# Will this change to a Trainium2 kernel pass its check?

The kernel runs 3 model parts in a row (loftr, wavlm, wan) on the 8 cores of one Trainium2 chip. It is written with Tile and Bass and kept as a source tree under src/, which a build step joins into one file. The check builds it, runs it in the instruction-level simulator with the race detector on, and compares the outputs with a reference. The source before the change passes.

## The change

~~~diff
--- a/src/common/vectors.py
+++ b/src/common/vectors.py
@@ -1,14 +1,17 @@
 from src.common.arena import Buf
 from src.common.types import BF16, F32
 from src.loftr.config import COLUMN_VECTORS as LOFTR
+from src.loftr.config import OWN_VECTORS
 from src.wan.config import COLUMN_VECTORS as WAN
 from src.wavlm.config import COLUMN_VECTORS as WAVLM
-BANKS = {"first": LOFTR, "later": WAVLM + WAN}
+BANKS = {"first": LOFTR, "own": OWN_VECTORS, "later": WAVLM + WAN}
 SIZES = {name: sum(e[1] for e in entries) for name, entries in BANKS.items()}
 BUFS = [
-    Buf("vec.rows_first", (128,), BF16, "start", "start"),
+    Buf("vec.rows_first", (128,), BF16, "start", "loftr.qkv"),
+    Buf("vec.rows_own", (128,), BF16, "start", "loftr.qkv"),
     Buf("vec.rows_later", (128,), BF16, "start", "loftr.down"),
     Buf("vec.cols_first", (SIZES["first"],), F32, "start", "loftr.up"),
+    Buf("vec.cols_own", (SIZES["own"],), F32, "start", "loftr.up"),
     Buf("vec.cols_later", (SIZES["later"],), F32, "start", "wan.end"),
 ]
 class Vectors:
--- a/src/loftr/attention.py
+++ b/src/loftr/attention.py
@@ -56,60 +56,61 @@
         root = k.sbuf("loftr.root")[:, 0 : (hi - lo) * PART].rearrange("p (t m) -> p t m", m=PART)
         k.nc.scalar.activation(root, total, ACT.Ln, bias=k.consts.value(FLOOR))
         k.nc.scalar.activation(root, root, ACT.Exp, scale=-1.0)
-        out = self.mix[:].rearrange("p s (j t) -> p t (s j)", t=TILES)[:, lo:hi, :]
-        k.nc.vector.tensor_tensor(out, mix, root, ALU.mult)
+        out = self.mix[:].rearrange("p s (t j) -> p t s j", t=TILES)[:, lo:hi, :, :]
+        k.nc.vector.tensor_tensor(out, *(x.rearrange("p t (s j) -> p t s j", s=8) for x in (mix, root)), ALU.mult)
 def heads(k):
     q = Qkv(k)
-    dve, pool = k.nc.vector, k.nc.gpsimd
     q.moments(0)
     q.moments(1)
-    q.roots(0)
+    q.roots(0, 1)
+    k.vectors.turn("first")
+    q.moments(2)
+    q.roots(2)
+    q.scalar_moments(3)
+    q.normalize(0)
+    q.normalize(1)
+    q.turn(0)
+    q.moments(4)
+    q.roots(4)
+    q.columns(0)
+    q.normalize(2)
+    q.normalize(3)
+    q.normalize(4)
+    q.project(0, "k")
+    q.turn(1)
+    q.project(0, "qv")
     biases(k)
-    q.moments(2)
-    q.normalize(0, dve)
-    q.normalize(1, pool)
-    q.turn(0)
-    q.moments(3)
-    q.roots(1)
-    q.columns(0)
-    q.normalize(2, dve)
-    q.normalize(3, pool)
-    q.moments(4)
-    q.roots(2)
-    q.project(0)
-    q.turn(1)
     q.exponents(0, "k")
     q.exponents(0, "q")
-    q.normalize(4, dve)
     q.turn(2)
     q.store(0, "k")
     q.store(0, "q")
-    q.values(0)
     k.live["loftr.heads"] = q
 def attend(k):
     q, a = k.live["loftr.heads"], Attention(k)
     q.columns(1)
+    q.values(0)
     q.columns(2)
     a.key_rows(0)
     a.scores(0)
     q.project(1)
+    q.exponents(1, "k")
+    q.exponents(1, "q")
     a.states(0)
     q.project(2)
-    q.exponents(1, "k")
-    q.exponents(1, "q")
     q.store(1, "k")
     q.store(1, "q")
     q.values(1)
     a.values(0)
     a.key_rows(1)
     a.scores(1)
-    a.divide(0)
     q.exponents(2, "k")
     q.exponents(2, "q")
+    a.states(1)
+    a.divide(0)
     q.store(2, "k")
     q.store(2, "q")
     q.values(2)
-    a.states(1)
     a.values(1)
     a.scores(2)
     a.states(2)
--- a/src/loftr/config.py
+++ b/src/loftr/config.py
@@ -7,9 +7,10 @@
 EPS = 1e-5
 FLOOR = 1e-6
 COLUMN_VECTORS = (
-    ("loftr_g_a", 6, 128, None), ("loftr_b_a", 6, 128, None), ("loftr_b_q", 1, 128, own_heads), ("loftr_b_k", 1, 128, own_heads),
+    ("loftr_g_a", 6, 128, None), ("loftr_b_a", 6, 128, None),
     ("loftr_g_m", 6, 128, None), ("loftr_b_m", 6, 128, None), ("loftr_b_mup", 12, 128, None),
 )
+OWN_VECTORS = (("loftr_b_q", 1, 128, own_heads), ("loftr_b_k", 1, 128, own_heads))
 ROW_BIASES = ("b_o", "b_mdown")
 SHARDS = {}
 
--- a/src/loftr/load.py
+++ b/src/loftr/load.py
@@ -1,7 +1,7 @@
 from src.common.consts import causal_table
 from src.common.own import own_heads, own_tokens
 from src.common.stream import Load
-from src.common.types import PART
+from src.common.types import CHUNK, PART
 from src.loftr.config import ROW_BIASES, TILES
 LOADS = [
     *(Load(f"loftr.w_{name}", own=128) for name in "kqv"), Load("loftr.w_o"), Load("loftr.w_mup:0"), Load("loftr.w_mup:1"),
@@ -14,16 +14,17 @@
 def rows(k, batch):
     k.live["loftr.x"] = x = k.sbuf("loftr.x")
     for i in range(TILES):
-        batch.add(x, x[i::TILES, :], k.ins["loftr_x"][own_tokens(k.pids[batch.queue], i), :])
+        batch.add(x, x[CHUNK * i : CHUNK * i + CHUNK, :], k.ins["loftr_x"][own_tokens(k.pids[batch.queue], i), :])
 def small(k, batch):
     nc, t = k.nc, k.live
     t["loftr.rows"], t["loftr.causal"] = rows, mask = k.sbuf("loftr.rows"), k.sbuf("loftr.causal")
     nc.gpsimd.memset(rows[0:3, :], 0.0)
     for i, name in enumerate(ROW_BIASES):
         batch.add(rows, rows[i : i + 1, :], k.ins["loftr_" + name].rearrange("(o c) -> o c", o=1))
-    own = k.ins["loftr_b_v"].rearrange("(o c) -> o c", o=1)[:, own_heads(k.pids[batch.queue], 128)]
-    batch.add(rows, rows[2:3, 0:128], own)
     batch.add(mask, mask[:], nc.inline_tensor(causal_table(), name="loftr_causal")[:, :])
     t["loftr.v"] = v = k.sbuf("loftr.v")
     nc.gpsimd.memset(v[:], 1.0)
+def own(k, batch):
+    rows = k.live["loftr.rows"]
+    batch.add(rows, rows[2:3, 0:128], k.ins["loftr_b_v"].rearrange("(o c) -> o c", o=1)[:, own_heads(k.pids[batch.queue], 128)])
 
--- a/src/loftr/mlp.py
+++ b/src/loftr/mlp.py
@@ -1,4 +1,4 @@
-from src.common.exchange import ROWS, SLOTS
+from src.common.exchange import SLOTS
 from src.common.linear import accumulate, row_bias
 from src.common.norm import layer_stats, normalize
 from src.common.transpose import columns_with_gain, rows_to_columns
@@ -54,10 +54,10 @@
         for i in range(3):
             at = slice(384 * n + i * 128, 384 * n + (i + 1) * 128)
             nc.tensor.transpose(ps[:, i, :], y[:, at], k.consts.ident[0:TOKENS, 0:TOKENS])
-        of_block, out = (x.rearrange("p k (j t) -> p k j t", j=16) for x in (ps[:], yT[:, 3 * n : 3 * n + 3, :]))
-        nc.vector.tensor_copy(out, of_block[:, :, :, 0:4])
+        of_block = ps[:].rearrange("p k (t j) -> p k j t", j=16)[:, :, :, 0:4]
+        nc.vector.tensor_copy(yT[:, 3 * n : 3 * n + 3, :].rearrange("p k (j t) -> p k j t", j=16), of_block)
     k.exchange.send(0, SLOTS, yT[:].rearrange("p k t -> p (k t)"))
-    k.exchange.send(1, ROWS, y[:], sizes=dict(t=5, j=16))
+    k.exchange.send(1, dict(repeat="R (t j) c -> S (R j) t c"), y[:], sizes=dict(t=5, j=16))
     k.exchange.close()
 def output(k):
     k.nc.sync.dma_start(out=k.outs[0].rearrange("(t p) c -> p t c", p=128), in_=k.live["loftr.y_all"][:])
--- a/src/loftr/plan.py
+++ b/src/loftr/plan.py
@@ -12,6 +12,7 @@
     Buf("loftr.causal", (128,), BF16, "start", "loftr.attn"),
     Buf("loftr.x_all", (D,), BF16, "start", "loftr.attn", bufs=TILES),
     Buf("loftr.x", (D,), BF16, "start", "loftr.out", rows=TOKENS),
+    Buf("loftr.junk", (D,), BF16, "loftr.qkv", "loftr.qkv"),
     Buf("loftr.hT", (6, TILES * PART), BF16, "loftr.qkv", "loftr.attn"),
     Buf("loftr.e", (256,), F32, "loftr.qkv", "loftr.attn", bufs=4),
     Buf("loftr.qT", (TILES * PART,), BF16, "loftr.qkv", "loftr.attn"),
--- a/src/loftr/qkv.py
+++ b/src/loftr/qkv.py
@@ -20,13 +20,23 @@
         for n in range(2):
             nc.vector.bn_stats(raw[:, n, :], self.x[i][:, D // 2 * n : D // 2 * (n + 1)])
         nc.vector.bn_aggr(self.stat[g][0][:, i % 2, :], raw[:])
-    def roots(self, g):
-        n = GROUPS[g][1] - GROUPS[g][0]
-        mv, rstd = self.stat[g]
-        inverse_root(self.k, rstd[:, 0:n], mv[:, 0:n, 1], EPS)
-    def normalize(self, i, engine):
+    def roots(self, *tiles):
+        mv, rstd = self.stat[tiles[0] // 2]
+        at = slice(tiles[0] % 2, tiles[-1] % 2 + 1)
+        inverse_root(self.k, rstd[:, at], mv[:, at, 1], EPS)
+    def scalar_moments(self, i):
+        k, nc, x, junk = self.k, self.k.nc, self.x[i][:], self.k.sbuf("loftr.junk")
         mv, rstd = self.stat[i // 2]
-        normalize(self.k, self.x[i][:], self.x[i][:], mv[:, i % 2, 0:1], rstd[:, i % 2 : i % 2 + 1], engine)
+        mean, root = mv[:, i % 2, 0:1], rstd[:, i % 2 : i % 2 + 1]
+        sums, minus = k.small("loftr_sums", [128, 2]), k.small("loftr_minus", [128, 1])
+        nc.scalar.activation(junk[:], x, ACT.Copy, accum_out=sums[:, 0:1])
+        nc.scalar.activation(minus[:], sums[:, 0:1], ACT.Copy, scale=-1.0 / D)
+        nc.scalar.activation(mean, sums[:, 0:1], ACT.Copy, scale=1.0 / D)
+        nc.scalar.activation(junk[:], x, ACT.Square, bias=minus[:], accum_out=sums[:, 1:2])
+        inverse_root(k, root, sums[:, 1:2], EPS, 1.0 / D)
+    def normalize(self, i):
+        mv, rstd = self.stat[i // 2]
+        normalize(self.k, self.x[i][:], self.x[i][:], mv[:, i % 2, 0:1], rstd[:, i % 2 : i % 2 + 1])
     def turn(self, g):
         k, (lo, hi) = self.k, GROUPS[g]
         self.banks[g] = banks = [k.psum([128, 3, (hi - lo) * PART], BF16) for _ in range(2)]
@@ -44,17 +54,19 @@
                     nc.vector.tensor_scalar(out, bank[:, n, :], gain[:, at], bias[:, at], op0=ALU.mult, op1=ALU.add)
                 else:
                     nc.scalar.activation(out, bank[:, n, :], ACT.Identity, bias=bias[:, at], scale=gain[:, at])
-    def project(self, g):
+    def project(self, g, names="kqv"):
         k, nc, t, (lo, hi) = self.k, self.k.nc, self.k.live, GROUPS[g]
-        if hi - lo == 1:
-            bank = k.psum([128, 3, PART])
-            views = bank[:, 0, :], bank[:, 1, :], bank[:, 2:3, :]
-        else:
-            views = k.psum([128, (hi - lo) * PART])[:], k.psum([128, (hi - lo) * PART])[:], k.psum([128, hi - lo, PART])[:]
-        self.ps |= {(g, name): view for name, view in zip("kqv", views)}
-        for name in "kq":
-            accumulate(nc, self.ps[g, name], [(t["loftr.w_" + name][:, f, :], self.hT[:, f, span(g)]) for f in range(6)])
-        for i in range(lo, hi):
+        if "k" in names:
+            if hi - lo == 1:
+                bank = k.psum([128, 3, PART])
+                views = bank[:, 0, :], bank[:, 1, :], bank[:, 2:3, :]
+            else:
+                views = k.psum([128, (hi - lo) * PART])[:], k.psum([128, (hi - lo) * PART])[:], k.psum([128, hi - lo, PART])[:]
+            self.ps |= {(g, name): view for name, view in zip("kqv", views)}
+        for name in names:
+            if name != "v":
+                accumulate(nc, self.ps[g, name], [(t["loftr.w_" + name][:, f, :], self.hT[:, f, span(g)]) for f in range(6)])
+        for i in range(lo, hi) if "v" in names else ():
             pairs = [(self.hT[:, f, i * PART : (i + 1) * PART], t["loftr.w_v"][:, f, :]) for f in range(6)]
             accumulate(nc, self.ps[g, "v"][:, i - lo, :], [row_bias(k, t["loftr.rows"], 3, 2, 0, 128, PART), *pairs])
     def exponents(self, g, name):
@@ -69,7 +81,7 @@
         out = self.k.live["loftr.v"][:, GROUPS[g][0] : GROUPS[g][1], :, 0:64]
         self.k.nc.scalar.copy(out, self.ps.pop((g, "v")).rearrange("p t (h c) -> p t h c", h=2))
 def biases(k):
-    k.vectors.turn("first")
+    k.vectors.turn("own")
     one = k.small("loftr_b1", [128, 2])
     k.live["loftr.b1"] = [one[:, 0:1], one[:, 1:2]]
     for n, name in enumerate("kq"):
--- a/src/schedule.py
+++ b/src/schedule.py
@@ -15,9 +15,9 @@
 LOGS, EXPS, GELU = "natural_log_exp_and_others", "exp_and_others", "gelu_apprx_tanh_and_others"
 WORK = {
     "start": (
-        loftr_load.tokens, batch("first", "scalar", ident, vectors_of("first"), loftr_load.small),
-        tables(LOGS), load("loftr.w_k", "loftr.w_q", "loftr.w_v"), batch("rows", "sync", loftr_load.rows),
-        load("loftr.w_o", "loftr.w_mup:0", "loftr.w_mup:1"),
+        loftr_load.tokens, tables(LOGS), batch("first", "scalar", ident, vectors_of("first"), loftr_load.small),
+        load("loftr.w_k"), batch("own", "sync", vectors_of("own"), loftr_load.own), load("loftr.w_q", "loftr.w_v", "loftr.w_o"),
+        batch("rows", "sync", loftr_load.rows), load("loftr.w_mup:0", "loftr.w_mup:1"),
         batch("later", "sync", vectors_of("later"), wavlm_load.small, other_tables, wan_load.small, wavlm_load.positions),
         opened("loftr.mix"), fill(4),
     ),
--- a/src/wavlm/out.py
+++ b/src/wavlm/out.py
@@ -8,7 +8,7 @@
     k.live["wavlm.x"] = x = k.sbuf("wavlm.x")
     for h, _ in halves.HALVES:
         for t in range(4):
-            k.nc.sync.dma_start(out=x[64 * h + t : 64 * h + 64 : 4, :], in_=k.live["loftr.y"][t::5, HALF * h : HALF * (h + 1)])
+            k.nc.sync.dma_start(out=x[64 * h + t : 64 * h + 64 : 4, :], in_=k.live["loftr.y"][16 * t : 16 * t + 16, HALF * h : HALF * (h + 1)])
 def out_projection(k):
     nc, t = k.nc, k.live
     t["wavlm.z"], t["wavlm.xn"] = z, xn = k.sbuf("wavlm.z"), k.sbuf("wavlm.xn")
~~~

## Review

The diff adds the bank "own" with the tiles vec.rows_own and vec.cols_own to src/common/vectors.py, and lets vec.rows_first live on to loftr.qkv. This read follows that hunk: how does the class Vectors load, turn and look up a bank, and which PSUM tile and engines does a turn use?

~~~text
$ cat -n src/common/vectors.py | sed -n '1,60p'
1	from src.common.arena import Buf
2	from src.common.types import BF16, F32
3	from src.loftr.config import COLUMN_VECTORS as LOFTR
4	from src.wan.config import COLUMN_VECTORS as WAN
5	from src.wavlm.config import COLUMN_VECTORS as WAVLM
6	BANKS = {"first": LOFTR, "later": WAVLM + WAN}
7	SIZES = {name: sum(e[1] for e in entries) for name, entries in BANKS.items()}
8	BUFS = [
9	    Buf("vec.rows_first", (128,), BF16, "start", "start"),
10	    Buf("vec.rows_later", (128,), BF16, "start", "loftr.down"),
11	    Buf("vec.cols_first", (SIZES["first"],), F32, "start", "loftr.up"),
12	    Buf("vec.cols_later", (SIZES["later"],), F32, "start", "wan.end"),
13	]
14	class Vectors:
15	    def __init__(self, k):
16	        self.k, self.at, self.banks = k, {}, {}
17	    def add(self, bank, batch):
18	        k = self.k
19	        self.banks[bank] = rows, cols = k.sbuf("vec.rows_" + bank), k.sbuf("vec.cols_" + bank)
20	        k.nc.vector.memset(rows[:], 0.0)
21	        at = 0
22	        for name, n, width, own in BANKS[bank]:
23	            src = k.ins[name]
24	            if len(src.shape) == 2:
25	                src = src.rearrange("o c -> (o c)")
26	            src = src.rearrange("(r p) -> r p", p=width)
27	            if own:
28	                src = src[own(k.pids[batch.queue], n), :]
29	            batch.add(rows, rows[at : at + n, 0:width], src)
30	            while name in self.at:
31	                name += "+"
32	            self.at[name] = (cols, at, n)
33	            at += n
34	    def turn(self, bank):
35	        nc, (rows, cols) = self.k.nc, self.banks.pop(bank)
36	        ps = self.k.psum([128, 128], BF16)
37	        nc.tensor.transpose(ps[:], rows[:], self.k.consts.ident)
38	        nc.vector.tensor_copy(cols[:], ps[:, 0 : SIZES[bank]])
39	    def tile(self, name):
40	        return self.at[name][0]
41	    def __getitem__(self, name):
42	        cols, at, n = self.at[name]
43	        return cols[:, at : at + n]
~~~

Lines 17 to 43 answer it: add takes both tiles from k.sbuf, clears the rows and loads them per entry; turn transposes the rows on nc.tensor into a k.psum tile and copies it by nc.vector. Buf, imported on line 1, carries the first and last stage of each buffer. From that import: how does src/common/arena.py place buffers by first and last stage, and what happens when stages overlap?

~~~text
$ cat -n src/common/arena.py | sed -n '1,80p'
1	import re
2	from dataclasses import dataclass
3	from src.common.stages import at
4	from src.common.types import F32, PART
5	SBUF_BYTES = 209_000
6	BANK = 2048
7	@dataclass(frozen=True)
8	class Buf:
9	    name: str
10	    shape: tuple
11	    dtype: object
12	    first: str
13	    last: str
14	    bufs: int = 1
15	    rows: int = PART
16	    @property
17	    def bytes(self):
18	        n = 4 if self.dtype == F32 else 2
19	        for d in self.shape:
20	            n *= d
21	        return -(-n // 32) * 32
22	    def meets(self, other):
23	        return at(self.first) <= at(other.last) and at(other.first) <= at(self.last)
24	def place(bufs):
25	    placed = []
26	    for b in sorted(bufs, key=lambda b: (-b.bytes * b.bufs, b.name)):
27	        size, low = b.bytes * b.bufs, 0
28	        for start, end, _ in sorted((s, e, o.name) for s, e, o in placed if b.meets(o)):
29	            if start - low >= size:
30	                break
31	            low = max(low, end)
32	        placed.append((low, low + size, b))
33	    top = max(e for _, e, _ in placed)
34	    assert top <= SBUF_BYTES, f"the plan needs {top} bytes of a partition"
35	    return {b.name: s for s, _, b in placed}, top
36	class Live(dict):
37	    def __init__(self, bufs):
38	        super().__init__()
39	        self.bufs, self.stage = bufs, "start"
40	    def __getitem__(self, name):
41	        b = self.bufs.get(name)
42	        assert b is None or at(b.first) <= at(self.stage) <= at(b.last), f"{name} in {self.stage}: planned for {b.first} ... {b.last}"
43	        return super().__getitem__(name)
44	class Arena:
45	    def __init__(self, tc, pool, psum, bufs):
46	        self.tc, self.pool, self.banks = tc, pool, psum
47	        self.bufs = {b.name: b for b in bufs}
48	        assert len(self.bufs) == len(bufs), "two buffers of one name"
49	        self.offsets, self.top = place(bufs)
50	        self.live = Live(self.bufs)
51	    def sbuf(self, name, rows=None):
52	        b = self.bufs[name]
53	        assert at(b.first) <= at(self.live.stage) <= at(b.last), f"{name} taken in {self.live.stage}: planned for {b.first} ... {b.last}"
54	        shape = [rows or b.rows, *b.shape]
55	        return self.pool.tile(shape, b.dtype, name=re.sub(r"\W", "_", name), tag=name, bufs=b.bufs, offset=self.offsets[name])
56	    def psum(self, shape, dtype=F32, kind="one"):
57	        return self.banks.tile(shape, dtype, name="ps_" + kind, tag=kind, **KINDS[kind])
58	KINDS = {"one": dict(offset=0, bufs=7), "warm": dict(offset=7 * BANK, bufs=1)}
~~~

Lines 22 to 35 place byte ranges first-fit by stage overlap, and lines 56 to 58 give kind "one" seven PSUM slots. Hazards so far: slot reuse while k, q or v projections wait, SBUF total with loftr.junk, changed token order, sync-queue order. From the qkv hunk: which step reads each projection bank last, and what do turn, columns and moments touch?

~~~text
$ cat -n src/loftr/qkv.py | sed -n '1,80p'
1	from src.common.linear import accumulate, row_bias
2	from src.common.norm import inverse_root, normalize
3	from src.common.types import ACT, ALU, BF16, PART
4	from src.loftr.config import D, EPS
5	GROUPS = ((0, 2), (2, 4), (4, 5))
6	def span(g):
7	    lo, hi = GROUPS[g]
8	    return slice(lo * PART, hi * PART)
9	class Qkv:
10	    def __init__(self, k):
11	        t = k.live
12	        self.k, self.x, self.hT = k, t["loftr.x_all"], k.sbuf("loftr.hT")
13	        t["loftr.qT"], t["loftr.kT"] = k.sbuf("loftr.qT"), k.sbuf("loftr.kT")
14	        self.stat, self.banks, self.ps, self.e = {}, {}, {}, {}
15	    def moments(self, i):
16	        k, nc, g = self.k, self.k.nc, i // 2
17	        if i % 2 == 0:
18	            self.stat[g] = k.small("loftr_mv", [128, 2, nc.vector.BN_AGGR_DIM]), k.small("loftr_rstd", [128, 2])
19	        raw = k.small("loftr_raw", [128, 2, nc.vector.BN_STATS_DIM])
20	        for n in range(2):
21	            nc.vector.bn_stats(raw[:, n, :], self.x[i][:, D // 2 * n : D // 2 * (n + 1)])
22	        nc.vector.bn_aggr(self.stat[g][0][:, i % 2, :], raw[:])
23	    def roots(self, g):
24	        n = GROUPS[g][1] - GROUPS[g][0]
25	        mv, rstd = self.stat[g]
26	        inverse_root(self.k, rstd[:, 0:n], mv[:, 0:n, 1], EPS)
27	    def normalize(self, i, engine):
28	        mv, rstd = self.stat[i // 2]
29	        normalize(self.k, self.x[i][:], self.x[i][:], mv[:, i % 2, 0:1], rstd[:, i % 2 : i % 2 + 1], engine)
30	    def turn(self, g):
31	        k, (lo, hi) = self.k, GROUPS[g]
32	        self.banks[g] = banks = [k.psum([128, 3, (hi - lo) * PART], BF16) for _ in range(2)]
33	        for i in range(lo, hi):
34	            at = slice((i - lo) * PART, (i - lo + 1) * PART)
35	            for f in range(6):
36	                k.nc.tensor.transpose(banks[f // 3][:, f % 3, at], self.x[i][:, f * 128 : (f + 1) * 128], k.consts.ident)
37	    def columns(self, g):
38	        k, nc = self.k, self.k.nc
39	        gain, bias = k.vectors["loftr_g_a"], k.vectors["loftr_b_a"]
40	        for b, bank in enumerate(self.banks.pop(g)):
41	            for n in range(3):
42	                at, out = slice(3 * b + n, 3 * b + n + 1), self.hT[:, 3 * b + n, span(g)]
43	                if b == 1:
44	                    nc.vector.tensor_scalar(out, bank[:, n, :], gain[:, at], bias[:, at], op0=ALU.mult, op1=ALU.add)
45	                else:
46	                    nc.scalar.activation(out, bank[:, n, :], ACT.Identity, bias=bias[:, at], scale=gain[:, at])
47	    def project(self, g):
48	        k, nc, t, (lo, hi) = self.k, self.k.nc, self.k.live, GROUPS[g]
49	        if hi - lo == 1:
50	            bank = k.psum([128, 3, PART])
51	            views = bank[:, 0, :], bank[:, 1, :], bank[:, 2:3, :]
52	        else:
53	            views = k.psum([128, (hi - lo) * PART])[:], k.psum([128, (hi - lo) * PART])[:], k.psum([128, hi - lo, PART])[:]
54	        self.ps |= {(g, name): view for name, view in zip("kqv", views)}
55	        for name in "kq":
56	            accumulate(nc, self.ps[g, name], [(t["loftr.w_" + name][:, f, :], self.hT[:, f, span(g)]) for f in range(6)])
57	        for i in range(lo, hi):
58	            pairs = [(self.hT[:, f, i * PART : (i + 1) * PART], t["loftr.w_v"][:, f, :]) for f in range(6)]
59	            accumulate(nc, self.ps[g, "v"][:, i - lo, :], [row_bias(k, t["loftr.rows"], 3, 2, 0, 128, PART), *pairs])
60	    def exponents(self, g, name):
61	        nc, ps = self.k.nc, self.ps[g, name]
62	        self.e[g, name] = e = self.k.sbuf("loftr.e")[:, 0 : ps.shape[1]]
63	        nc.vector.tensor_scalar(e, ps, self.k.vectors["loftr_b_" + name], 0.0, op0=ALU.add, op1=ALU.min)
64	        nc.scalar.activation(e, e, ACT.Exp)
65	    def store(self, g, name):
66	        out, one = self.k.live[f"loftr.{name}T"][:, span(g)], self.k.live["loftr.b1"]["kq".index(name)]
67	        self.k.nc.vector.scalar_tensor_tensor(out, self.ps.pop((g, name)), one, self.e.pop((g, name)), op0=ALU.add, op1=ALU.max)
68	    def values(self, g):
69	        out = self.k.live["loftr.v"][:, GROUPS[g][0] : GROUPS[g][1], :, 0:64]
70	        self.k.nc.scalar.copy(out, self.ps.pop((g, "v")).rearrange("p t (h c) -> p t h c", h=2))
71	def biases(k):
72	    k.vectors.turn("first")
73	    one = k.small("loftr_b1", [128, 2])
74	    k.live["loftr.b1"] = [one[:, 0:1], one[:, 1:2]]
75	    for n, name in enumerate("kq"):
76	        k.nc.vector.tensor_scalar_add(one[:, n : n + 1], k.vectors["loftr_b_" + name], 1.0)
~~~

Lines 60 to 70 answer its first part: exponents reads a k or q bank, store pops and reads it last, values pops v on nc.scalar. In the diff heads then asks slots in order: first, turn 0 twice, project three, turn 1 twice, own, turn 2 twice, before store(0). From arena line 57: how does the pool in lib choose a slot and release it?

~~~text
$ grep -rnE 'def (tile|tile_pool|release|_release|alloc|_alloc|acquire|rotate|pop_slot|_pick)\w*\(|\b(deadlock|Deadlock)|accum_out: ' lib/concourse
(library or docs, not printed)
~~~

The hits shown were mainly signatures and deadlock reporting; they did not show the slot rule. The same question remains for the docs: in what order are slots of a tag reused, when is a slot freed, and does accum_out overwrite?

~~~text
$ grep -rnE 'bufs=|\bslots?\b.*(free|releas|wait|reus|rotat|turn|last|next|order)|accum_out|accumulator.*(overwrit|zero|reset)|in order of (request|issue)' docs
(library or docs, not printed)
~~~

The docs pointed to 02-tile.md line 48, overlapping hand-placed tiles get waits on first write, line 206, under Manual schedule, the compile ends in a deadlock where the slot that an instruction waits for is freed by nothing but later work on its own engine, and line 224, slots come from a free pool. Accumulator overwriting was not shown. From arena lines 24 to 35: which buffers overlap loftr.junk, vec.rows_first and vec.rows_own, and can the top exceed 209000?

~~~text
$ grep -rnE 'Buf\(|STAGES|"[a-z]+\.qkv",.*"[a-z]+\.attn"|^(D|TILES|TOKENS|CHUNK|PART|HALF) *=|^D, ' src
src/wan/config.py:2:D, HALF = 1536, 768
src/wan/config.py:3:TILES = 12
src/wan/config.py:5:TOKENS = 64
src/wan/plan.py:5:    Buf("wan.w_mod/b", (TILES, 768), BF16, "wavlm.mlp", "wan.attn"),
src/wan/plan.py:6:    Buf("wan.w_mod/a", (TILES, 384), BF16, "wavlm.qkv", "wavlm.gather"),
src/wan/plan.py:7:    Buf("wan.w_ck", (TILES, 256), BF16, "wavlm.qkv", "wan.values"),
src/wan/plan.py:8:    Buf("wan.w_cv", (TILES, 256), BF16, "wavlm.gather", "wan.attn"),
src/wan/plan.py:9:    Buf("wan.w_q", (TILES, 256), BF16, "wavlm.attn", "wan.values"),
src/wan/plan.py:10:    Buf("wan.w_k", (TILES, 256), BF16, "wavlm.attn", "wan.values"),
src/wan/plan.py:11:    Buf("wan.w_v", (TILES, 256), BF16, "wavlm.gather", "wan.v"),
src/wan/plan.py:12:    Buf("wan.w_o:0", (6, D), BF16, "wan.mod", "wan.out"),
src/wan/plan.py:13:    Buf("wan.w_o:1", (6, D), BF16, "wan.x", "wan.out"),
src/wan/plan.py:14:    Buf("wan.w_cq:0", (6, D), BF16, "wan.qk", "wan.queries"),
src/wan/plan.py:15:    Buf("wan.w_cq:1", (6, D), BF16, "wan.qk", "wan.queries"),
src/wan/plan.py:16:    Buf("wan.w_co:0", (6, D), BF16, "wan.gates", "wan.crossout"),
src/wan/plan.py:17:    Buf("wan.w_co:1", (6, D), BF16, "wan.gates", "wan.crossout"),
src/wan/plan.py:18:    Buf("wan.w_up", (TILES, HIDDEN), BF16, "wan.gates", "wan.up"),
src/wan/plan.py:19:    Buf("wan.w_down", (HTILES, D), BF16, "wan.gates", "wan.down"),
src/wan/plan.py:22:    Buf("wan.rows", (D,), BF16, "start", "wan.reduce"),
src/wan/plan.py:23:    Buf("wan.cos_in", (4, 64), BF16, "start", "loftr.down"),
src/wan/plan.py:24:    Buf("wan.sin_in", (4, 64), BF16, "start", "loftr.down"),
src/wan/plan.py:25:    Buf("wan.twice", (4, 64, 2), BF16, "start", "loftr.down", bufs=2),
src/wan/plan.py:26:    Buf("wan.cosT", (512,), BF16, "loftr.qkv", "wan.rope"),
src/wan/plan.py:27:    Buf("wan.sinT", (512,), BF16, "loftr.qkv", "wan.rope"),
src/wan/plan.py:28:    Buf("wan.mem", (2, D), BF16, "wavlm.qkv", "wan.values"),
src/wan/plan.py:29:    Buf("wan.memT", (TILES, MEMORY), BF16, "wavlm.attn", "wan.attn"),
src/wan/plan.py:30:    Buf("wan.silu", (TILES,), BF16, "wavlm.attn", "wan.values"),
src/wan/plan.py:31:    Buf("wan.mod_own/b", (6,), F32, "wan.values", "wan.queries"),
src/wan/plan.py:32:    Buf("wan.mod/b", (48,), F32, "wan.x", "wan.reduce"),
src/wan/plan.py:33:    Buf("wan.mod_own/a", (3,), F32, "wavlm.attn", "wan.mod"),
src/wan/plan.py:34:    Buf("wan.mod/a", (24,), F32, "wavlm.attn", "wan.reduce"),
src/wan/plan.py:35:    Buf("wan.gate2", (HALF,), F32, "wan.gates", "wan.out"),
src/wan/plan.py:36:    Buf("wan.gate5", (HALF,), F32, "wan.gates", "wan.reduce"),
src/wan/plan.py:37:    Buf("wan.ck", (2, MEMORY), BF16, "wavlm.gather", "wan.crossout"),
src/wan/plan.py:38:    Buf("wan.cv", (2, 256), BF16, "wan.memory", "wan.crossout"),
src/wan/plan.py:39:    Buf("wan.csq", (2, MEMORY), BF16, "wavlm.gather", "wan.values"),
src/wan/plan.py:40:    Buf("wan.cstat", (MEMORY,), F32, "wavlm.gather", "wan.attn"),
src/wan/plan.py:41:    Buf("wan.cstat_all", (MEMORY,), F32, "wavlm.mlp", "wan.attn"),
src/wan/plan.py:42:    Buf("wan.crk", (MEMORY,), F32, "wan.v", "wan.attn"),
src/wan/plan.py:43:    Buf("wan.ck_all", (8, 2, MEMORY), BF16, "wan.x", "wan.cross"),
(179 lines in all)
~~~

The 40 lines shown, of 179, come from src/wan alone; they do not show the buffers of loftr and wavlm that lie beside loftr.junk, so the top stays open. From the attention.py hunk, which also moves values(0), states and divide: do the PSUM tiles live at each step of heads and attend fit seven slots, and is each read before its slot must be reused?

~~~text
$ cat -n src/loftr/attention.py | sed -n '1,80p'
1	from src.common.exchange import SWAP_COLUMNS
2	from src.common.types import ACT, ALU, BF16, PART
3	from src.loftr.config import FLOOR, TILES
4	from src.loftr.qkv import GROUPS, Qkv, biases
5	HEADS = ((0, slice(0, 64)), (1, slice(64, 128)))
6	def tile(i):
7	    return slice(i * PART, (i + 1) * PART)
8	class Attention:
9	    def __init__(self, k):
10	        t = k.live
11	        self.k, self.q, self.keys, self.v = k, t["loftr.qT"], t["loftr.kT"], t["loftr.v"]
12	        self.rows, self.s, self.mix = k.sbuf("loftr.k_rows"), k.sbuf("loftr.s"), k.sbuf("loftr.mix")
13	        self.state, self.ps = {}, {}
14	    def scores(self, g):
15	        k, nc, (lo, hi) = self.k, self.k.nc, GROUPS[g]
16	        banks = [k.psum([128, hi - lo, 128]) for _ in HEADS]
17	        for i in range(lo, hi):
18	            for h, p in HEADS:
19	                nc.tensor.matmul(banks[h][:, i - lo, :], self.keys[p, tile(i)], self.q[p, tile(i)], start=True, stop=True)
20	        mask = k.live["loftr.causal"][:].unsqueeze(1).to_broadcast([128, hi - lo, 128])
21	        for h, _ in HEADS:
22	            nc.vector.tensor_tensor(self.s[:, h, lo:hi, :], banks[h][:], mask, ALU.mult)
23	    def key_rows(self, g):
24	        k, lo, hi = self.k, GROUPS[g][0], min(GROUPS[g][1], TILES - 1)
25	        if lo < hi:
26	            ps = k.psum([128, hi - lo, 128], BF16)
27	            for i in range(lo, hi):
28	                k.nc.tensor.transpose(ps[:, i - lo, :], self.keys[:, tile(i)], k.consts.ident)
29	            k.nc.scalar.copy(self.rows[:, lo:hi, :], ps[:])
30	    def states(self, g):
31	        k, lo, hi = self.k, max(GROUPS[g][0], 1), GROUPS[g][1]
32	        ps = k.psum([128, hi - lo, 65])
33	        for j in range(hi - 1):
34	            first = max(lo, j + 1)
35	            for h, p in HEADS:
36	                v = self.v[:, j, h, :].unsqueeze(1).to_broadcast([128, hi - first, 65])
37	                k.nc.tensor.matmul(ps[p, first - lo :, :], self.rows[:, j, p], v, start=j == 0, stop=j == hi - 2, skip_group_check=True)
38	        state = k.sbuf("loftr.state")
39	        k.nc.scalar.copy(state[:, 0 : hi - lo, :], ps[:])
40	        self.state |= {i: state[:, i - lo, :] for i in range(lo, hi)}
41	    def values(self, g):
42	        k, nc, (lo, hi) = self.k, self.k.nc, GROUPS[g]
43	        bank = k.psum([128, 2, hi - lo, 128])
44	        self.ps[g] = mix, total = bank[:, 0, :, :], bank[:, 1, :, :]
45	        for i in range(lo, hi):
46	            for h, p in HEADS:
47	                s, flags = self.s[:, h, i, :], dict(stop=i == 0, skip_group_check=True)
48	                nc.tensor.matmul(mix[p, i - lo, :], self.v[:, i, h, 0:64], s, start=i == lo, **flags)
49	                nc.tensor.matmul(total[p, i - lo, :], k.consts.ones[:, 0:64], s, start=False, **flags)
50	            for h, p in HEADS if i else ():
51	                q, flags = self.q[p, tile(i)], dict(start=False, stop=True, skip_group_check=True)
52	                nc.tensor.matmul(mix[p, i - lo, :], self.state[i][p, 0:64], q, **flags)
53	                nc.tensor.matmul(total[p, i - lo, :], self.state[i][p, 64:65].to_broadcast([64, 64]), q, **flags)
54	    def divide(self, g):
55	        k, (lo, hi), (mix, total) = self.k, GROUPS[g], self.ps.pop(g)
56	        root = k.sbuf("loftr.root")[:, 0 : (hi - lo) * PART].rearrange("p (t m) -> p t m", m=PART)
57	        k.nc.scalar.activation(root, total, ACT.Ln, bias=k.consts.value(FLOOR))
58	        k.nc.scalar.activation(root, root, ACT.Exp, scale=-1.0)
59	        out = self.mix[:].rearrange("p s (j t) -> p t (s j)", t=TILES)[:, lo:hi, :]
60	        k.nc.vector.tensor_tensor(out, mix, root, ALU.mult)
61	def heads(k):
62	    q = Qkv(k)
63	    dve, pool = k.nc.vector, k.nc.gpsimd
64	    q.moments(0)
65	    q.moments(1)
66	    q.roots(0)
67	    biases(k)
68	    q.moments(2)
69	    q.normalize(0, dve)
70	    q.normalize(1, pool)
71	    q.turn(0)
72	    q.moments(3)
73	    q.roots(1)
74	    q.columns(0)
75	    q.normalize(2, dve)
76	    q.normalize(3, pool)
77	    q.moments(4)
78	    q.roots(2)
79	    q.project(0)
80	    q.turn(1)
~~~

By qkv.py, the order in the diff and lines 14 to 60, heads peaks at project three, turn 1 two, turn 2 two, seven with own freed by its nc.vector copy. So in heads PE needs no slot freed by later PE work. From the diff's names: where are inverse_root, normalize, small, own_tokens, batch, SLOTS, ROWS and CHUNK defined, and how?

~~~text
$ grep -rnE 'repeat|ROWS\b|SLOTS\b|SWAP_COLUMNS|CHUNK\b|def (small|own_|inverse_root|normalize|batch|add\b|close|flush)|class (Batch|Load|Own)|self\.smalls?\b|sizes' src/common
src/common/norm.py:2:def inverse_root(k, out, x, eps, scale=1.0):
src/common/norm.py:18:def normalize(k, out, x, mean, rstd, engine=None):
src/common/halves.py:3:ROWS = 64
src/common/halves.py:38:    return view.unsqueeze(3).to_broadcast([128, n, 2, ROWS])
src/common/stream.py:9:class Load:
src/common/stream.py:15:class Batch:
src/common/stream.py:18:    def add(self, tile, out, src):
src/common/consts.py:4:from src.common.types import BF16, CHUNK, F32, PART
src/common/consts.py:24:        fold[p, t, 4 * (p % CHUNK) + t] = 1
src/common/steps.py:9:def batch(name, queue, *adders, gate=""):
src/common/steps.py:18:def close(k):
src/common/vectors.py:17:    def add(self, bank, batch):
src/common/own.py:2:from src.common.types import CHUNK, PART
src/common/own.py:4:def own_heads(pid, n):
src/common/own.py:6:def own_share(pid, n, first=0):
src/common/own.py:8:def own_rows(first):
src/common/own.py:10:def own_tokens(pid, tile):
src/common/own.py:11:    return bass.ds(pid * CHUNK + tile * PART, CHUNK)
src/common/exchange.py:20:    def close(self):
src/common/exchange.py:26:SLOTS = dict(repeat="R p c -> S p R c")
src/common/exchange.py:27:ROWS = dict(repeat="R (j t) c -> S (R j) t c")
src/common/exchange.py:28:SWAP_COLUMNS = dict(rearrange="R p S c -> S p R c")
src/common/exchange.py:29:SWAP_ROWS = dict(rearrange="R (S j) t c -> S (R j) t c")
src/common/types.py:9:CHUNK = 16
src/common/kernel.py:30:    def small(self, name, shape, dtype=F32):
src/common/kernel.py:37:    def batch(self, queue, name):
~~~

The definitions are named: own.py line 11 gives tile times PART plus pid times CHUNK, exchange.py line 27 orders ROWS as j then t, and the diff reverses that. The result lines do not show how repeat is carried out. From exchange.py line 27: can a pattern whose (R j) group is no longer one stride be built and moved, and into which layout?

~~~text
$ cat -n src/common/exchange.py | sed -n '1,80p'
1	from src.common.types import CORES
2	GROUP = [list(range(CORES))]
3	class Exchange:
4	    def __init__(self, k, buffers):
5	        self.k, self.buffers = k, buffers
6	        self.arrived = {}
7	        self.open_name = None
8	    def open(self, name, stream=None):
9	        k = self.k
10	        for b in self.buffers[name]:
11	            k.live[b] = k.sbuf(b)
12	        outs = [k.live[b][:] for b in self.buffers[name]]
13	        self.open_name, self.block = name, k.tc.collective(replica_groups=GROUP, shared_outs=outs, sems=len(outs), stream=stream)
14	        self.cc, self.turn = self.block.__enter__(), 0
15	        self.incs = [0] * len(outs)
16	    def send(self, buf, form, src, dst=None, **more):
17	        name = self.buffers[self.open_name][buf]
18	        dst = self.k.live[name][:] if dst is None else dst
19	        self.incs[buf] += self.cc.remote_dma_broadcast_einops(dst, src, remote_sem=self.cc.sems[buf], **form, **more)
20	    def close(self):
21	        for sem, inc, name in zip(self.cc.sems, self.incs, self.buffers[self.open_name]):
22	            wait = self.cc.wait_inc(sem, inc, acquire=[self.k.live[name][:]])
23	            self.arrived.setdefault(self.open_name, wait)
24	        self.block.__exit__(None, None, None)
25	        self.open_name = None
26	SLOTS = dict(repeat="R p c -> S p R c")
27	ROWS = dict(repeat="R (j t) c -> S (R j) t c")
28	SWAP_COLUMNS = dict(rearrange="R p S c -> S p R c")
29	SWAP_ROWS = dict(rearrange="R (S j) t c -> S (R j) t c")
~~~

Lines 18 to 22 answer in part: the form is passed to remote_dma_broadcast_einops with sizes, and the increments it returns are the ones close hands to wait_inc; whether the library accepts the new pattern was not shown. From stream.py line 15, found with the diff's batch: how does Batch guard loftr.rows when two batches on scalar and sync both write it?

~~~text
$ cat -n src/common/stream.py | sed -n '1,70p'
1	import re
2	from dataclasses import dataclass
3	from src.common.order import after
4	from src.common.own import own_heads, own_share
5	from src.common.types import PART
6	RING = 8
7	PIECE = 1536
8	@dataclass(frozen=True)
9	class Load:
10	    buf: str
11	    own: int = 0
12	    share: tuple = ()
13	    rows: int = PART
14	    gate: str = ""
15	class Batch:
16	    def __init__(self, k, queue, name):
17	        self.k, self.queue, self.name, self.items, self.tiles = k, queue, name, [], []
18	    def add(self, tile, out, src):
19	        self.items.append((out, src))
20	        if not any(tile is t for t in self.tiles):
21	            self.tiles.append(tile)
22	    def issue(self, gate=""):
23	        k = self.k
24	        sem = k.tc.alloc_semaphore("batch_" + self.name)
25	        with k.tc.tile_critical(name="batch_" + self.name, done={(sem, 16 * len(self.items)): self.tiles}) as section:
26	            for out, src in self.items:
27	                self.queue.dma_start(out=out, in_=src).then_inc(sem, 16)
28	        if gate:
29	            after(k.tc, section, k.exchange.arrived[gate], "the exchange has the DMA engines to itself")
30	class Stream:
31	    def __init__(self, k, loads):
32	        self.k, self.loads, self.count = k, {load.buf: load for load in loads}, 0
33	        self.ring = [k.tc.alloc_semaphore(f"stream{i}") for i in range(RING)]
34	    def issue(self, *names):
35	        for name in names:
36	            self._issue(self.loads.pop(name))
37	    def _issue(self, load):
38	        k = self.k
39	        sem, self.count = self.ring[self.count % RING], self.count + 1
40	        k.live[load.buf] = tile = k.sbuf(load.buf)
41	        name, _, half = load.buf.partition("/")[0].partition(":")
42	        src = k.ins[name.replace(".", "_")].rearrange("(k p) n -> p k n", p=load.rows)
43	        if half:
44	            n = src.shape[1] // 2
45	            src = src[:, n * int(half) : n * int(half) + n, :]
46	        if load.share:
47	            src = src[:, :, own_share(k.pid, *load.share)]
48	        if load.own:
49	            src = src[:, :, own_heads(k.pid, load.own)]
50	        n = -(-src.shape[2] // PIECE)
51	        width = src.shape[2] // n
52	        with k.tc.tile_critical(name="load_" + re.sub(r"\W", "_", load.buf), done={(sem, 16 * n): [tile]}) as section:
53	            for lo in range(0, n * width, width):
54	                at = slice(lo, lo + width)
55	                k.nc.sync.dma_start(out=tile[0 : load.rows, :, at], in_=src[:, :, at]).then_inc(sem, 16)
56	        if load.gate:
57	            after(k.tc, section, k.exchange.arrived[load.gate], "the exchange has the DMA engines to itself")
~~~

Lines 18 to 27 answer in part: each batch has its own semaphore and lists its tiles under done, so loftr.rows stands in two sections, and what a reader then waits for was not shown. For arena lines 34 and 53: which buffers start in start or loftr.qkv beside loftr.junk, and in which stage do heads and attend run?

~~~text
$ grep -rnE 'Buf\(.*"(start|loftr\.qkv)", "|attention\.(heads|attend)|loftr_attention|^    "loftr\.(qkv|attn)"' src
src/wan/plan.py:22:    Buf("wan.rows", (D,), BF16, "start", "wan.reduce"),
src/wan/plan.py:23:    Buf("wan.cos_in", (4, 64), BF16, "start", "loftr.down"),
src/wan/plan.py:24:    Buf("wan.sin_in", (4, 64), BF16, "start", "loftr.down"),
src/wan/plan.py:25:    Buf("wan.twice", (4, 64, 2), BF16, "start", "loftr.down", bufs=2),
src/wan/plan.py:26:    Buf("wan.cosT", (512,), BF16, "loftr.qkv", "wan.rope"),
src/wan/plan.py:27:    Buf("wan.sinT", (512,), BF16, "loftr.qkv", "wan.rope"),
src/wan/plan.py:53:    Buf("wan.b_v", (256,), BF16, "start", "wan.values"),
src/wavlm/plan.py:5:    Buf("wavlm.w_q", (6, 128), BF16, "start", "wavlm.qkv"),
src/wavlm/plan.py:6:    Buf("wavlm.w_k", (6, 128), BF16, "start", "wavlm.qkv"),
src/wavlm/plan.py:7:    Buf("wavlm.w_v", (6, 128), BF16, "start", "wavlm.qkv"),
src/wavlm/plan.py:8:    Buf("wavlm.w_o", (6, D), BF16, "loftr.qkv", "wavlm.out"),
src/wavlm/plan.py:11:    Buf("wavlm.rows", (D,), BF16, "start", "wavlm.reduce"),
src/wavlm/plan.py:12:    Buf("wavlm.gains", (4, HALF), BF16, "loftr.qkv", "wavlm.end"),
src/wavlm/plan.py:13:    Buf("wavlm.pos", (2, 2, 256), BF16, "start", "wavlm.attn"),
src/wavlm/plan.py:15:    Buf("wavlm.hT", (8, 6 * TOKENS), BF16, "loftr.qkv", "wavlm.qkv"),
src/wavlm/plan.py:18:    Buf("wavlm.kp", (2, 512), BF16, "start", "wavlm.attn"),
src/schedule.py:24:    "loftr.qkv": (attention.heads,),
src/schedule.py:25:    "loftr.attn": (
src/schedule.py:26:        attention.attend, load("loftr.w_mdown:0", "loftr.w_mdown:1", "wavlm.w_q", "wavlm.w_k", "wavlm.w_v"),
src/schedule.py:34:        wavlm_attention.attend,
src/schedule.py:59:    "wan.attn": (wan_attention.attend, memory.scale_keys, memory.values),
src/common/warm.py:3:BUFS = [Buf("warm", (512,), BF16, "start", "wan.end")]
src/common/consts.py:8:    Buf("consts", (sum(COLUMNS.values()),), BF16, "start", "wan.end"),
src/common/consts.py:9:    Buf("ident", (128,), BF16, "start", "wan.end"),
src/common/consts.py:10:    Buf("ones", (128,), BF16, "start", "wan.end"),
src/common/consts.py:11:    Buf("const_values", (8,), F32, "start", "wan.end"),
src/common/consts.py:12:    Buf("ones32", (128,), F32, "start", "wan.attn"),
src/common/consts.py:13:    Buf("pair_mean", (128,), F32, "start", "wan.crossout"),
src/common/vectors.py:9:    Buf("vec.rows_first", (128,), BF16, "start", "start"),
src/common/vectors.py:10:    Buf("vec.rows_later", (128,), BF16, "start", "loftr.down"),
src/common/vectors.py:11:    Buf("vec.cols_first", (SIZES["first"],), F32, "start", "loftr.up"),
src/common/vectors.py:12:    Buf("vec.cols_later", (SIZES["later"],), F32, "start", "wan.end"),
src/loftr/plan.py:5:    *(Buf(f"loftr.w_{name}", (6, 128), BF16, "start", "loftr.attn") for name in "qkv"),
src/loftr/plan.py:6:    Buf("loftr.w_o", (6, D), BF16, "start", "loftr.out"),
src/loftr/plan.py:7:    Buf("loftr.w_mup:0", (3, HIDDEN), BF16, "start", "loftr.up"),
src/loftr/plan.py:8:    Buf("loftr.w_mup:1", (3, HIDDEN), BF16, "start", "loftr.up"),
src/loftr/plan.py:11:    Buf("loftr.rows", (D,), BF16, "start", "loftr.down"),
src/loftr/plan.py:12:    Buf("loftr.causal", (128,), BF16, "start", "loftr.attn"),
src/loftr/plan.py:13:    Buf("loftr.x_all", (D,), BF16, "start", "loftr.attn", bufs=TILES),
src/loftr/plan.py:14:    Buf("loftr.x", (D,), BF16, "start", "loftr.out", rows=TOKENS),
(51 lines in all)
~~~

Line 24 puts heads in loftr.qkv and lines 25 to 26 put attend in loftr.attn, so the asserts at arena lines 42 and 53 hold; the list is cut at 40 of 51, so the byte total is not complete. From stream.py line 25 and exchange.py line 19: what do the docs say of done with a tile in several sections, einops broadcast and accum_out?

~~~text
$ grep -rnE '\bdone=|`done`|done=\{|_einops|activation.*accum_out|tile_critical\(' docs
(library or docs, not printed)
~~~

The docs' answer, 02-tile.md line 147: a section's values count from its entry and whole tiles are listed; a tile listed by two sections is not treated in the lines shown, nor is accumulator overwriting. PSUM slots, stages and token order were worked through on read lines. Open: the byte total, norm.py, the library's check of the new einops pattern. Does the changed kernel pass?

## Verdict

1. The change moves loftr_b_q and loftr_b_k from bank first to a new bank own, reorders heads and attend, moves tile 3's moments to nc.scalar, and turns token order from (j t) to (t j).
2. Row lifetimes: turn (vectors.py 34-38) reads the rows in heads, which schedule.py line 24 puts in loftr.qkv. Both row buffers now last until loftr.qkv, so arena.py lines 22-31 keep them apart from buffers that begin there. loftr.junk is taken in that stage, so line 53 holds.
3. PSUM weighs most: seven slots (arena.py line 58). Before turn(2), project holds three and turn(1) two; own is freed by the copy at vectors.py line 38. Turn(2) makes seven. In attend, scores 2, project(1) 3, states 1 and project(2) 1 make seven; the scores and states slots are freed by nc.vector and nc.scalar reads (attention.py 22, 39). No cycle follows.
4. Data order: values(0) still precedes states(0) and a.values(0). cols_first is turned before columns(0), cols_own before exponents.
5. Token order: own.py line 11 takes 16 tokens per tile; the hunks of the x rows and mix write t-major order, and those of yT, the y exchange and wavlm.x read loftr.y or its transpose in that order, while yT itself stays (j t).
6. loftr.rows now stands in two sections with separate semaphores (stream.py 24-27); that readers wait for both is likely, not shown.
7. Open: total bytes, norm.py, accumulator overwriting, einops acceptance and other readers of loftr.y. Each is likely harmless.

Forecast: passes.

## The check

~~~text
tile_stack_loftr_wavlm_wan.py: 47 modules, 1870 lines
Relative error of output 0 in the simulator: 3.005e-03
Relative error of output 1 in the simulator: 8.285e-03
Relative error of output 2 in the simulator: 7.938e-03
1 passed
~~~

## What the pass rests on

The run passed with errors of 3.005e-03, 8.285e-03 and 7.938e-03. vec.rows_own is read by turn("own") after junk and the first part of hT are written, so its last stage may carry the most weight; the placed neighbours decide it. From arena.py lines 24 to 32: which sizes and stages do the buffers of loftr/plan.py have?

~~~text
$ cat -n src/loftr/plan.py | sed -n '1,50p'
1	from src.common.arena import Buf
2	from src.common.types import BF16, F32, PART
3	from src.loftr.config import D, HIDDEN, TILES, TOKENS
4	BUFS = [
5	    *(Buf(f"loftr.w_{name}", (6, 128), BF16, "start", "loftr.attn") for name in "qkv"),
6	    Buf("loftr.w_o", (6, D), BF16, "start", "loftr.out"),
7	    Buf("loftr.w_mup:0", (3, HIDDEN), BF16, "start", "loftr.up"),
8	    Buf("loftr.w_mup:1", (3, HIDDEN), BF16, "start", "loftr.up"),
9	    Buf("loftr.w_mdown:0", (6, D), BF16, "loftr.attn", "loftr.down"),
10	    Buf("loftr.w_mdown:1", (6, D), BF16, "loftr.attn", "loftr.down"),
11	    Buf("loftr.rows", (D,), BF16, "start", "loftr.down"),
12	    Buf("loftr.causal", (128,), BF16, "start", "loftr.attn"),
13	    Buf("loftr.x_all", (D,), BF16, "start", "loftr.attn", bufs=TILES),
14	    Buf("loftr.x", (D,), BF16, "start", "loftr.out", rows=TOKENS),
15	    Buf("loftr.junk", (D,), BF16, "loftr.qkv", "loftr.qkv"),
16	    Buf("loftr.hT", (6, TILES * PART), BF16, "loftr.qkv", "loftr.attn"),
17	    Buf("loftr.e", (256,), F32, "loftr.qkv", "loftr.attn", bufs=4),
18	    Buf("loftr.qT", (TILES * PART,), BF16, "loftr.qkv", "loftr.attn"),
19	    Buf("loftr.kT", (TILES * PART,), BF16, "loftr.qkv", "loftr.attn"),
20	    Buf("loftr.v", (TILES, 2, 65), BF16, "start", "loftr.attn"),
21	    Buf("loftr.k_rows", (4, 128), BF16, "loftr.qkv", "loftr.attn"),
22	    Buf("loftr.s", (2, TILES, 128), BF16, "loftr.qkv", "loftr.attn"),
23	    Buf("loftr.state", (2, 65), BF16, "loftr.qkv", "loftr.attn", bufs=2),
24	    Buf("loftr.root", (256,), F32, "loftr.qkv", "loftr.attn", bufs=2),
25	    Buf("loftr.mix", (8, TOKENS), BF16, "loftr.attn", "loftr.up"),
26	    Buf("loftr.mix_in", (8, TOKENS), BF16, "start", "loftr.out"),
27	    Buf("loftr.x2", (D,), F32, "loftr.out", "loftr.down", rows=TOKENS),
28	    Buf("loftr.x2n", (D,), BF16, "loftr.out", "loftr.up", rows=TOKENS),
29	    Buf("loftr.h2T", (6, TOKENS), BF16, "loftr.up", "loftr.up"),
30	    Buf("loftr.zh", (6, TOKENS), F32, "loftr.up", "loftr.up", bufs=2),
31	    Buf("loftr.hid", (12, TOKENS), BF16, "loftr.up", "loftr.down"),
32	    Buf("loftr.y", (D,), BF16, "loftr.down", "wavlm.attn", rows=TOKENS),
33	    Buf("loftr.yT", (6, 64), BF16, "loftr.down", "wavlm.attn"),
34	    Buf("loftr.y_all", (TILES, D), BF16, "loftr.qkv", "wavlm.gather"),
35	]
36	EXCHANGES = {"loftr.mix": ("loftr.mix_in",), "loftr.y": ("wavlm.hT", "loftr.y_all")}
~~~

The earlier search gave the wavlm buffers that begin in start or loftr.qkv, with their shapes and stages; its pattern left out those that begin later. From src/wavlm/plan.py lines 5 to 18 as printed there: which sizes and stages do the buffers of this plan have, beside vec.rows_own?

~~~text
$ cat -n src/wavlm/plan.py | sed -n '1,50p'
1	from src.common.arena import Buf
2	from src.common.types import BF16, F32
3	from src.wavlm.config import D, HALF, HIDDEN, TOKENS
4	BUFS = [
5	    Buf("wavlm.w_q", (6, 128), BF16, "start", "wavlm.qkv"),
6	    Buf("wavlm.w_k", (6, 128), BF16, "start", "wavlm.qkv"),
7	    Buf("wavlm.w_v", (6, 128), BF16, "start", "wavlm.qkv"),
8	    Buf("wavlm.w_o", (6, D), BF16, "loftr.qkv", "wavlm.out"),
9	    Buf("wavlm.w_up", (6, HIDDEN), BF16, "wavlm.qkv", "wavlm.mlp"),
10	    Buf("wavlm.w_down", (3, D), BF16, "wavlm.qkv", "wavlm.mlp"),
11	    Buf("wavlm.rows", (D,), BF16, "start", "wavlm.reduce"),
12	    Buf("wavlm.gains", (4, HALF), BF16, "loftr.qkv", "wavlm.end"),
13	    Buf("wavlm.pos", (2, 2, 256), BF16, "start", "wavlm.attn"),
14	    Buf("wavlm.x", (HALF,), BF16, "wavlm.qkv", "wavlm.out"),
15	    Buf("wavlm.hT", (8, 6 * TOKENS), BF16, "loftr.qkv", "wavlm.qkv"),
16	    Buf("wavlm.hTv", (6, 512), BF16, "wavlm.qkv", "wavlm.qkv"),
17	    Buf("wavlm.qT", (512,), BF16, "wavlm.qkv", "wavlm.attn"),
18	    Buf("wavlm.kp", (2, 512), BF16, "start", "wavlm.attn"),
19	    Buf("wavlm.v", (4, 128), BF16, "wavlm.qkv", "wavlm.attn"),
20	    Buf("wavlm.p", (1, 256), BF16, "wavlm.attn", "wavlm.attn", bufs=4),
21	    Buf("wavlm.pT", (2, 2, 128), BF16, "wavlm.attn", "wavlm.attn", bufs=4),
22	    Buf("wavlm.mix", (8, TOKENS), BF16, "wavlm.attn", "wavlm.gather"),
23	    Buf("wavlm.mix_all", (8, TOKENS), BF16, "loftr.down", "wavlm.out"),
24	    Buf("wavlm.z", (HALF,), F32, "wavlm.out", "wavlm.gather"),
25	    Buf("wavlm.xn", (HALF,), BF16, "wavlm.out", "wavlm.gather"),
26	    Buf("wavlm.x1", (HALF,), F32, "wavlm.gather", "wavlm.reduce"),
27	    Buf("wavlm.t", (3, 2, TOKENS), BF16, "wavlm.gather", "wavlm.gather"),
28	    Buf("wavlm.h2", (3, 2, TOKENS), BF16, "wavlm.gather", "wan.mod"),
29	    Buf("wavlm.h2T", (8, 6 * TOKENS), BF16, "wavlm.attn", "wavlm.mlp"),
30	    Buf("wavlm.hid", (3, 512), BF16, "wavlm.mlp", "wavlm.mlp"),
31	    Buf("wavlm.part", (4, D), BF16, "wavlm.mlp", "wavlm.end"),
32	    Buf("wavlm.parts", (4, D), BF16, "wavlm.gather", "wavlm.reduce"),
33	    Buf("wavlm.z2", (HALF,), F32, "wavlm.reduce", "wavlm.end"),
34	    Buf("wavlm.y", (HALF,), BF16, "wavlm.reduce", "wan.up"),
35	    Buf("wavlm.y_all", (4, D), BF16, "wan.gates", "wan.up"),
36	]
37	EXCHANGES = {
38	    "wavlm.mix": ("wavlm.mix_all",),
39	    "wavlm.h2": ("wavlm.h2T",),
40	    "wavlm.parts": ("wavlm.parts", "wan.mod/a"),
41	}
~~~

The two plans show that loftr.junk covers loftr.qkv alone, while loftr.w_mdown:0 and :1 begin in loftr.attn; the low bytes are thus likely free for junk and for a vec.rows_own that ended in start. From 02-tile.md line 48, found earlier: does Tile wait, refuse or let a read of an overwritten overlapping tile through?

~~~text
$ cat -n docs/trainium-docs/programming-models/02-tile.md | sed -n '44,52p'
(library or docs, not printed)
~~~

Line 48 of 02-tile.md answers it: tiles placed with offset=, as arena.py line 55 places them, may overlap, and Tile then makes the first write of a tile wait for the last use of every tile that was written before it in the same place. With vec.rows_own ending in start, it and loftr.junk no longer meet, and first fit likely puts both at the lowest bytes. Does the kernel then stop because junk's write and the turn of own wait on each other?

The stage loftr.qkv as the last one of vec.rows_own keeps its bytes apart from loftr.junk, which scalar_moments(3) writes long before turn("own") reads the rows. With start instead, place likely puts both at the lowest offset, free in start and loftr.qkv because loftr.w_mdown begins in loftr.attn. The first write of junk then waits for the transpose of the rows, which nc.tensor holds behind turn(1); turn(1) needs normalize(3), which needs scalar_moments(3). The kernel should deadlock, likely at the build.

~~~diff
--- a/src/common/vectors.py
+++ b/src/common/vectors.py
@@ -8,7 +8,7 @@
 SIZES = {name: sum(e[1] for e in entries) for name, entries in BANKS.items()}
 BUFS = [
     Buf("vec.rows_first", (128,), BF16, "start", "loftr.qkv"),
-    Buf("vec.rows_own", (128,), BF16, "start", "loftr.qkv"),
+    Buf("vec.rows_own", (128,), BF16, "start", "start"),
     Buf("vec.rows_later", (128,), BF16, "start", "loftr.down"),
     Buf("vec.cols_first", (SIZES["first"],), F32, "start", "loftr.up"),
     Buf("vec.cols_own", (SIZES["own"],), F32, "start", "loftr.up"),
~~~

The check fails with a deadlock, likely at the build from Tile's scheduler, with vec_rows_own and loftr_junk named as tile slots. If Tile does not wait for the later read, a bad read of vec_rows_own follows instead.

~~~text
tile_stack_loftr_wavlm_wan.py: 47 modules, 1870 lines
E   concourse.bass_interp.DeadlockException: Deadlock detected!
E   Tile loftr_junk_298 (needed by I-301, InstActivation from src/loftr/qkv.py:32) is waiting for a slot of tag 'loftr.junk' of pool 'arena' (bufs=1); live tiles on the bytes of that tag's free slots: vec_rows_own_157.
E   If tiles on the same bytes must be live at the same time, give one of them other bytes, for example with offset= or a larger ring window.
Core 0 deadlocked waiting for tile slot loftr_junk_298 (space=SB, bytes=196608, tag=Some("loftr.junk_arena_95")) in I-301
(cores stuck: [0]; every core's waits and its program are in check.log)
1 failed
~~~

## Why

The change plans vec.rows_own (src/common/vectors.py) through loftr.qkv, the stage of loftr.junk, so place in src/common/arena.py gives them separate bytes, and the check passed. In heads, scalar_moments(3) writes junk before biases turns the rows of own; that turn stands after turn(1), which transposes tile 3, normalized with those moments. With only that last stage set to start, Tile's scheduler stopped at the build: loftr_junk_298, needed at qkv.py line 32, waited for bytes that vec_rows_own_157 held. The message shows this wait; heads gives the rest of the cycle. The two runs isolate this lifetime; PSUM slots and token order were not varied.

A row buffer planned for start alone but turned in loftr.qkv held before the change and deadlocked when junk, whose write comes earlier in heads, shared its bytes; planned through loftr.qkv, it held.

Read before the verdict: src/common/vectors.py:1-60, src/common/arena.py:1-80, src/loftr/qkv.py:1-80, src/loftr/attention.py:1-80, src/common/exchange.py:1-80, src/common/stream.py:1-70.
